# Will this change to a Trainium2 kernel pass its check?

The kernel runs 3 model parts in a row (tinyllama, hgrn, minicpm2) on the 8 cores of one Trainium2 chip. It is written with Tile and Bass and kept as a source tree under src/, which a build step joins into one file. The check builds it, runs it in the instruction-level simulator with the race detector on, and compares the outputs with a reference. The source before the change passes.

## The change

~~~diff
--- a/src/common/arena.py
+++ b/src/common/arena.py
@@ -42,7 +42,7 @@
     "m_down": (H0, [128, 4, 1536], BF16),
     "xt": (X0, [128, 3, 2048], BF16),
     "hT": (H0, [128, 16, 384], BF16),
-    "junk": (RD + 8192, [128, 2048], BF16),
+    "junk": (Y0, [128, 2048], BF16),
     "qk": (Y0, [128, 3, 5, 64], F32),
     "turned": (Y0 + 3840, [128, 3, 5, 64], BF16),
     "v": (Y0 + 5760, [128, 3, 64], BF16),
@@ -116,7 +116,7 @@
     "tu3": (HT + 2464, [128, 96], F32),
     "hid3": (HT + 2848, [128, 4, 24], BF16),
     "tx3": (RBT, [128, 2, 288], BF16),
-    "vexp": (RBT + 1152, [72, 128], BF16),
+    "vexp": (RBT + 1152, [72, 64], BF16),
     "sq3": (Z0, [128, 288], BF16),
     "y2": (Z0, [128, 288], BF16),
     "diag3": (Z0 + 576, [72, 72], BF16),
@@ -126,11 +126,19 @@
     "r3": (Z0 + 928, [24, 4], F32),
     "diag24": (Z0 + 960, [24, 24], F32),
     "rb24": (Z0 + 1056, [128, 2, 24], F32),
+    "low3": (RBT + 1280, [64, 24, 3], F32),
 }
-_ALL = "rx0 rx1 rx2 txr ps ident ones onesf identf half eps parity vec diag rb stat ms rtok txp txw tg th tw tu hid x2 h_gate h_up h_down m_qkv kT"
+_ALL = (
+    "rx0 rx1 rx2 txr ps ident ones onesf identf half eps parity vec diag rb stat ms rtok txp txw tg th tw tu hid x2 "
+    "h_gate h_up h_down m_qkv kT "
+)
 USED = {
-    "first": f"{_ALL} rx3 txs sq xt t_kv t_qkv t_o t_gate t_tail t_up t_down h_yuf h_o m_kraw vraw g0 causal trig own junk ss rs hT qk turned v qkT rope nmx e esum rcp pT x1 hx zf tf zu trail zy ty ts raw2 bias own2 own2g xs xr",
-    "second": f"{_ALL} m_v m_o rx3 m_gate m_up m_down xr trig3 qblk pick x3 h3 sq3 r3 x4 diag24 rb24 qkv3 new3 rope3 knew vexp p3 top3 diag3 pT3 mixT tg3 th3 tw3 tu3 hid3 tx3 y2",
+    "first": _ALL
+    + "rx3 txs sq xt t_kv t_qkv t_o t_gate t_tail t_up t_down h_yuf h_o m_kraw vraw g0 causal trig own junk ss rs hT "
+    "qk turned v qkT rope nmx e esum rcp pT x1 hx zf tf zu trail zy ty ts raw2 bias own2 own2g xs xr ",
+    "second": _ALL
+    + "m_v m_o rx3 m_gate m_up m_down xr trig3 qblk pick x3 h3 sq3 r3 x4 diag24 rb24 qkv3 new3 rope3 knew vexp p3 "
+    "top3 diag3 pT3 mixT low3 tg3 th3 tw3 tu3 hid3 tx3 y2 ",
 }
 BY_DVE = {"first": "", "second": "rows2"}
 def open_all(nc, base, psum):
--- a/src/hgrn/gates.py
+++ b/src/hgrn/gates.py
@@ -13,7 +13,7 @@
     n = TOK[c]
     return k.m.hx[:, 12 * AT[c] + n * b : 12 * AT[c] + n * b + n]
 def gain(k, c, rx, arrived, read):
-    nc, m, s = k.nc, k.m, k.s
+    nc, s = k.nc, k.s
     nc.vector.wait_ge(*arrived)
     nc.vector.wait_ge(s.fA, read)
     for b in range(NB):
--- a/src/minicpm2/attend.py
+++ b/src/minicpm2/attend.py
@@ -3,7 +3,7 @@
 from src.common import stream
 from src.common.arena import BF16, bank
 from src.common.flip import flip
-from src.minicpm2.config import BLK, G, PAIRS, PAST, ROWS
+from src.minicpm2.config import BLK, G, PAIRS, PAST, ROWS, SEQ
 ALU = mybir.AluOpType
 def scores(k, nd, ready):
     nc, m, s = k.nc, k.m, k.s
@@ -54,23 +54,23 @@
     return nd + 1
 def mix(k, nd, turned, expanded):
     nc, m, s = k.nc, k.m, k.s
-    ps = bank(m, nd % 3)[:, 0:ROWS]
+    ps = bank(m, nd % 3)[:, 0 : 6 * SEQ].rearrange("p (b x) -> p b x", x=6)
     nc.tensor.wait_ge(s.m3, 4)
     nc.tensor.wait_ge(s.eD, max(turned, nd - 2))
     nc.tensor.wait_ge(s.eA, expanded)
     nc.tensor.wait_ge(*stream.loaded(k, 13))
-    nc.tensor.matmul(ps, m.vexp[:], m.diag3[:], start=True, stop=False, skip_group_check=True)
-    for j in range(PAIRS):
-        for i in range(BLK):
-            for half in range(2):
-                at = 6 * j + 3 * half
-                out = ps[64 * half : 64 * half + 64, at : at + 3]
-                op = nc.tensor.matmul(out, m.m_v[:, 2 * j + half, i, :], m.pT3[:, i, at : at + 3], start=False, stop=i == BLK - 1, skip_group_check=True)
+    for b in range(SEQ):
+        for i in (0, 2):
+            w = m.m_v[:, b, i : i + 2, :].rearrange("p k e -> p (k e)")
+            nc.tensor.matmul(ps[:, b, :], w, m.pT3[:, i : i + 2, G * b : G * b + G], start=b == i == 0, stop=i == 2, skip_group_check=True)
+            if b == i == 0:
+                nc.tensor.matmul(ps[0:64, :, 0:G], m.vexp[:, 0:64], m.diag3[:], start=False, stop=False, skip_group_check=True)
+        op = nc.tensor.matmul(ps[0:64, b, 0:G], m.m_v[:, b, 4, :], m.pT3[:, 4, G * b : G * b + G], start=False, stop=True, skip_group_check=True)
     op.then_inc(s.fD, 1)
-    view = ps.rearrange("p (j h g) -> p h g j", h=2, g=G)
-    nc.vector.wait_ge(s.fD, nd + 1)
-    for half in range(2):
-        op = nc.vector.tensor_copy(out=m.mixT[:, :, half::2], in_=view[64 * half : 64 * half + 64, half])
-    op.then_inc(s.eD, 1)
+    v = nc.vector
+    v.wait_ge(s.fD, nd + 1)
+    v.tensor_copy(out=m.low3[:], in_=ps[64:128, :, G : 2 * G]).then_inc(s.sm, 1)
+    v.wait_ge(s.sm, 2)
+    v.tensor_tensor(out=m.mixT[:].rearrange("p g b -> p b g"), in0=ps[0:64, :, 0:G], in1=m.low3[:], op=ALU.add).then_inc(s.eD, 1)
     return nd + 1
 
--- a/src/minicpm2/config.py
+++ b/src/minicpm2/config.py
@@ -1,5 +1,5 @@
 ALL = ("core_a", "core_b", "hbm")
-SEQ, PAST, D, FFN = 24, 640, 1536, 3840
+SEQ, PAST, D = 24, 640, 1536
 NB = D // 128
 G, HEAD = 3, 64
 PAIRS, BLK, ROWS = SEQ // 2, PAST // 128, SEQ * G
--- a/src/minicpm2/project.py
+++ b/src/minicpm2/project.py
@@ -42,11 +42,10 @@
         v.tensor_copy(out=place, in_=pt[rows, 0:3, half::2].rearrange("p g j -> p j g"))
         op = v.tensor_copy(out=m.knew[rows, :], in_=pt[rows, 3, half::2])
     op.then_inc(s.eD, 1)
-    ps = bank(m, 3 + na % 3)[0:72, 0:128]
+    ps = bank(m, 3 + na % 3)[0:72, 0:64]
     nc.tensor.wait_ge(s.a3, 2)
     nc.tensor.wait_ge(s.eA, na - 2)
-    for half in range(2):
-        op = nc.tensor.matmul(ps[:, 64 * half : 64 * half + 64], m.pick[:], m.new3[:, 4, :], start=half == 0, stop=half == 1, skip_group_check=True)
+    op = nc.tensor.matmul(ps, m.pick[:], m.new3[:, 4, :], start=True, stop=True)
     op.then_inc(s.fA, 1)
     nc.scalar.wait_ge(s.fA, na + 1)
     nc.scalar.activation(out=m.vexp[:], in_=ps, func=ACTF.Copy).then_inc(s.eA, 1)
--- a/src/tinyllama/config.py
+++ b/src/tinyllama/config.py
@@ -1,7 +1,7 @@
 from src.common.chunks import AT, GROUP, TOK, cols
 ALL = ("core_a", "core_b", "hbm")
 PAIRS = ("core_a", "core_b")
-D, FFN = 2048, 5632
+D = 2048
 NB = D // 128
 PAIRWISE = (*range(0, NB, 2), *range(1, NB, 2))
 HEADS = 4
--- a/src/tinyllama/embed.py
+++ b/src/tinyllama/embed.py
@@ -2,7 +2,6 @@
 from src.common import norm
 from src.common.arena import BF16, EPS, bank
 from src.common.consts import READY
-from src.common.flip import flip
 from src.tinyllama.config import D
 ALU, ACTF = mybir.AluOpType, mybir.ActivationFunctionType
 def pack(k):
@@ -10,34 +9,33 @@
     nc.gpsimd.wait_ge(s.kv, 32)
     for i in range(2):
         nc.gpsimd.tensor_copy(out=m.t_qkv[:, :, 256 + 64 * i : 320 + 64 * i], in_=m.t_kv[:, i]).then_inc(s.kv, 1)
-def block(k, t, nd):
+def run(k, nd):
     nc, m, s = k.nc, k.m, k.s
-    if t == 0:
-        nc.tensor.wait_ge(s.cst, READY)
-        nc.vector.wait_ge(s.g0, 16)
-    nc.scalar.wait_ge(s.xin[t], 16)
-    nc.scalar.wait_ge(s.sq, t)
-    nc.scalar.activation(out=m.junk[:], in_=m.xt[:, t, :], func=ACTF.Square, accum_out=m.ss[:, t : t + 1]).then_inc(s.sq, 1)
-    x = m.xt[:, t, :].rearrange("q (p b) -> q b p", b=16)
-    for half in range(2):
-        n = nd + half
-        pt = bank(m, n % 3, BF16).rearrange("p (b t) -> p b t", b=8)
-        nc.tensor.wait_ge(s.xin[t], 16)
-        if n >= 3:
-            nc.tensor.wait_ge(s.eD, n - 2)
-        flip(k, [(pt[:, i, :], x[:, 8 * half + i, :]) for i in range(8)]).then_inc(s.fD, 1)
-        nc.vector.wait_ge(s.fD, n + 1)
-        gain = m.g0[:, 8 * half : 8 * half + 8].unsqueeze(2).to_broadcast([128, 8, 128])
-        out = m.hT[:, 8 * half : 8 * half + 8, t * 128 : t * 128 + 128]
-        nc.vector.tensor_tensor(out=out, in0=pt, in1=gain, op=ALU.mult).then_inc(s.eD, 1)
-    return nd + 2
-def root(k, t):
-    nc, m, s = k.nc, k.m, k.s
-    ss, one, eighth = m.ss[:, t : t + 1], m.rs[:, t : t + 1], m.rs[:, 3 + t : 4 + t]
-    nc.vector.wait_ge(s.sq, t + 1)
-    nc.vector.tensor_scalar(out=ss, in0=ss, scalar1=1.0 / D, scalar2=EPS, op0=ALU.mult, op1=ALU.add).then_inc(s.ms, 1)
-    nc.gpsimd.wait_ge(s.ms, t + 1)
-    norm.power(k, one, ss).then_inc(s.rstd, 1)
-    nc.gpsimd.wait_ge(s.rstd, 2 * t + 1)
-    nc.gpsimd.tensor_scalar(out=eighth, in0=one, scalar1=0.125, scalar2=None, op0=ALU.mult).then_inc(s.rstd, 1)
+    nc.tensor.wait_ge(s.cst, READY)
+    nc.vector.wait_ge(s.g0, 16)
+    for t in range(3):
+        nc.scalar.wait_ge(s.xin[t], 16)
+        nc.scalar.wait_ge(s.sq, t)
+        nc.scalar.activation(out=m.junk[:], in_=m.xt[:, t, :], func=ACTF.Square, accum_out=m.ss[:, t : t + 1]).then_inc(s.sq, 1)
+        x = m.xt[:, t, :].rearrange("q (p b) -> q b p", b=16)
+        for half in range(2):
+            n = nd + 2 * t + half
+            pt = bank(m, n % 3, BF16).rearrange("p (b t) -> p b t", b=8)
+            nc.tensor.wait_ge(s.xin[t], 16)
+            if n >= 3:
+                nc.tensor.wait_ge(s.eD, n - 2)
+            for i in range(8):
+                op = nc.tensor.transpose(pt[:, i, :], x[:, 8 * half + i, :], m.ident[:])
+            op.then_inc(s.fD, 1)
+            nc.vector.wait_ge(s.fD, n + 1)
+            gain = m.g0[:, 8 * half : 8 * half + 8].unsqueeze(2).to_broadcast([128, 8, 128])
+            out = m.hT[:, 8 * half : 8 * half + 8, t * 128 : t * 128 + 128]
+            nc.vector.tensor_tensor(out=out, in0=pt, in1=gain, op=ALU.mult).then_inc(s.eD, 1)
+    nc.vector.wait_ge(s.sq, 3)
+    nc.vector.tensor_scalar(out=m.ss[:, 0:3], in0=m.ss[:, 0:3], scalar1=1.0 / D, scalar2=EPS, op0=ALU.mult, op1=ALU.add).then_inc(s.ms, 1)
+    nc.gpsimd.wait_ge(s.ms, 1)
+    norm.power(k, m.rs[:, 0:3], m.ss[:, 0:3]).then_inc(s.rstd, 1)
+    nc.gpsimd.wait_ge(s.rstd, 1)
+    nc.gpsimd.tensor_scalar(out=m.rs[:, 3:6], in0=m.rs[:, 0:3], scalar1=0.125, scalar2=None, op0=ALU.mult).then_inc(s.rstd, 1)
+    return nd + 6
 
--- a/src/tinyllama/plan.py
+++ b/src/tinyllama/plan.py
@@ -2,8 +2,8 @@
 from src.common import stream
 from src.common.stream import blocks
 from src.tinyllama.config import FULL
-def x(k, *blocks_of_tokens):
-    for t in blocks_of_tokens:
+def x(k):
+    for t in range(3):
         k.nc.sync.dma_start(out=k.m.xt[:, t, :], in_=k.ins["tinyllama_x"][t * 128 : t * 128 + 128, :]).then_inc(k.s.xin[t], 16)
 def qkv(k):
     m, ins = k.m, k.ins
--- a/src/tinyllama/project.py
+++ b/src/tinyllama/project.py
@@ -17,7 +17,7 @@
     op.then_inc(s.fA, 1)
 def drain(k, t, na):
     nc, s = k.nc, k.s
-    nc.scalar.wait_ge(s.rstd, 2 * t + 2)
+    nc.scalar.wait_ge(s.rstd, 2)
     nc.scalar.wait_ge(s.fA, na + 1)
     _scale(k, t, bank(k.m, 3 + na % 3)).then_inc(s.eA, 1)
     turn(k, t, (s.eA, na + 1))
@@ -30,7 +30,6 @@
             op.then_inc(s.late, 1)
         between(b)
 def scale_late(k, t):
-    k.nc.scalar.wait_ge(k.s.rstd, 2 * t + 2)
     k.nc.scalar.wait_ge(k.s.late, 1)
     _scale(k, t, bank(k.m, 7)).then_inc(k.s.late, 1)
 def _block(k, t, b, ps):
--- a/src/tinyllama/run.py
+++ b/src/tinyllama/run.py
@@ -6,9 +6,8 @@
 def attention(k, n):
     m, s, pool = k.m, k.s, k.nc.gpsimd
     consts.matrices(k)
-    plan.x(k, 0)
+    plan.x(k)
     plan.qkv(k)
-    plan.x(k, 1, 2)
     plan.small(k)
     plan.o(k, (s.fA, 1))
     plan.gate_up(k, 0)
@@ -17,6 +16,7 @@
     plan.gate_up(k, 2, (s.sent[1], 32))
     consts.first(k)
     embed.pack(k)
+    n.d = consts.vectors(k, embed.run(k, 0))
     seen, exped, turned = {}, {}, {}
     def step(u):
         if u < 12:
@@ -31,20 +31,12 @@
         if u >= 3:
             free = (s.mixed, 1 + (u - 3) % 4 // 2) if u >= 11 else (s.late, 2) if u >= 5 else None
             attend.mix(k, u - 3, turned[u - 3], free)
-    n.d = embed.block(k, 0, 0)
-    embed.root(k, 0)
     warm.up(k, 7)
-    project.fill(k, 0, 0, 2)
-    n.d = embed.block(k, 1, n.d)
-    embed.root(k, 1)
-    project.drain(k, 0, 0)
-    project.fill(k, 1, 1, 4)
-    n.d = embed.block(k, 2, n.d)
-    embed.root(k, 2)
-    n.d = seen[0] = project.flip(k, 0, n.d)
-    project.drain(k, 1, 1)
-    n.d = seen[1] = project.flip(k, 1, n.d)
-    n.d = consts.vectors(k, n.d)
+    for t in range(2):
+        project.fill(k, t, t, 2 * t + 2)
+    for t in range(2):
+        project.drain(k, t, t)
+        n.d = seen[t] = project.flip(k, t, n.d)
     n.a = 2
     project.fill_late(k, 2, 6, lambda b: step(b // 4) if b % 4 == 3 else None)
     for u in range(4, 15):
~~~

## Review

The diff moves junk to Y0, narrows vexp, adds low3 at RBT + 1280, rewrites the MiniCPM2 mix and the TinyLlama embed. Which byte ranges does src/common/arena.py give to Y0 and RBT, and which tiles share them?

~~~text
$ cat -n src/common/arena.py | sed -n '1,80p'
1	from types import SimpleNamespace
2	from concourse import mybir
3	F32, BF16 = mybir.dt.float32, mybir.dt.bfloat16
4	EPS = 1e-6
5	RA, RB, RC, RD = (24576 * i for i in range(4))
6	RAT, RBT, RDT = RA + 23040, RB + 23040, RD + 15360
7	RXS = 4
8	RX = (0, 8192, 12288, 20480, 24576)
9	RX0 = 4 * 24576
10	TXR = RX0 + RX[RXS]
11	X0 = TXR + 9216
12	H0 = X0 + 12288
13	Y0 = H0 + 15360
14	W0 = Y0 + 12288
15	E0 = W0 + 16384
16	C0 = E0 + 8448
17	Z0 = C0 + 13952
18	BYTES = Z0 + 1280
19	HT, WT = H0 + 12288, W0 + 13312
20	TABLE = {
21	    **{f"rx{i}": (RX0 + RX[i], [128, (RX[i + 1] - RX[i]) // 2], BF16) for i in range(RXS)},
22	    "txr": (TXR, [128, 4608], BF16),
23	    "t_qkv": (RA, [128, 16, 384], BF16),
24	    "t_o": (RA + 12288, [128, 16, 256], BF16),
25	    "t_gate": (RB, [128, 16, 640], BF16),
26	    "t_tail": (RB + 20480, [128, 16, 128], BF16),
27	    "t_up": (RC, [128, 16, 640], BF16),
28	    "t_kv": (RD, [128, 2, 16, 64], BF16),
29	    "t_down": (RD, [128, 6, 2048], BF16),
30	    "h_yuf": (RA, [128, 3, 12, 192], BF16),
31	    "h_o": (RA + 13824, [96, 2, 1536], BF16),
32	    "h_gate": (RB, [128, 12, 512], BF16),
33	    "h_up": (Y0, [128, 12, 512], BF16),
34	    "h_down": (X0, [128, 4, 1536], BF16),
35	    "m_kraw": (H0, [128, 24, 5, 64], BF16),
36	    "m_qkv": (RB + 15360, [128, 12, 320], BF16),
37	    "kT": (RC, [128, 12, 640], BF16),
38	    "m_o": (RC + 15360, [64, 3, 1536], BF16),
39	    "m_v": (RD, [128, 24, 5, 64], BF16),
40	    "m_gate": (RA, [128, 12, 480], BF16),
41	    "m_up": (RA + 11520, [128, 12, 480], BF16),
42	    "m_down": (H0, [128, 4, 1536], BF16),
43	    "xt": (X0, [128, 3, 2048], BF16),
44	    "hT": (H0, [128, 16, 384], BF16),
45	    "junk": (RD + 8192, [128, 2048], BF16),
46	    "qk": (Y0, [128, 3, 5, 64], F32),
47	    "turned": (Y0 + 3840, [128, 3, 5, 64], BF16),
48	    "v": (Y0 + 5760, [128, 3, 64], BF16),
49	    "qkT": (Y0 + 6144, [128, 3, 384], BF16),
50	    "e": (Y0 + 8448, [128, 3, 384], BF16),
51	    "rope": (W0, [128, 2, 4, 160], F32),
52	    "own": (W0 + 5120, [128, 3, 256], BF16),
53	    "pT": (W0 + 7168, [128, 3, 384], BF16),
54	    "hid": (W0, [128, 6, 384], BF16),
55	    "tg": (W0 + 4608, [128, 2, 256], F32),
56	    "th": (W0 + 6656, [128, 2, 256], F32),
57	    "tw": (W0 + 8704, [128, 2, 256], F32),
58	    "tu": (W0 + 10752, [128, 2, 256], F32),
59	    "x1": (W0 + 13312, [128, 2, 384], F32),
60	    "hx": (RDT, [128, 12 * 384], BF16),
61	    "zf": (W0, [96, 2, 256], F32),
62	    "tf": (W0 + 2048, [96, 2, 256], F32),
63	    "zu": (W0 + 4096, [96, 2, 256], F32),
64	    "trail": (W0 + 6144, [96, 2, 384], F32),
65	    "zy": (W0 + 9216, [96, 2, 256], F32),
66	    "ty": (W0 + 11264, [96, 2, 256], F32),
67	    "ts": (RAT, [96, 2, 384], BF16),
68	    "raw2": (E0, [128, 576], BF16),
69	    "own2": (E0 + 1152, [128, 576], F32),
70	    "own2g": (E0 + 3456, [128, 576], F32),
71	    "x2": (E0 + 5760, [128, 576], F32),
72	    "xs": (E0 + 8064, [128, 3, 24], F32),
73	    "ident": (C0, [128, 128], BF16),
74	    "ones": (C0 + 256, [128, 128], BF16),
75	    "causal": (C0 + 512, [128, 128], BF16),
76	    "identf": (C0 + 768, [128, 128], F32),
77	    "onesf": (C0 + 1280, [128, 128], F32),
78	    "half": (C0 + 1792, [128, 1], F32),
79	    "eps": (C0 + 1824, [128, 1], F32),
80	    "parity": (C0 + 1856, [8, 2], F32),
~~~

Lines 1 to 80 and the diff place junk at Y0, 4096 bytes by its shape, over qk and the first 256 bytes of turned, with h_up also at Y0. By lines 5 to 6 and the diff, low3 starts at RB + 24320 and holds 288 bytes, so it ends at RB + 24608, 32 bytes past RC where kT begins (line 37). Hazards: that overlap, the count of s.sm, junk over qk, rstd and ms counts, stale PSUM accumulation. Where are sm, ms, rstd and sq used across src/?

~~~text
$ grep -rnE '\bs\.(sm|ms|rstd|sq|late|g0|cst)\b|"sm"|\bsm\b' src
src/minicpm2/attend.py:31:    op.then_inc(s.sm, 1)
src/minicpm2/attend.py:32:    v.wait_ge(s.sm, 1)
src/common/consts.py:20:    m, pool, cst = k.m, k.nc.gpsimd, k.s.cst
src/common/consts.py:37:    nc.scalar.dma_start(out=m.g0[:], in_=k.ins["tinyllama_g_a"][:].rearrange("(p k) -> p k", p=128)).then_inc(s.g0, 16)
src/common/sems.py:10:    *("tn", "ta", "m3", "a3", "p3", "sm", "trig3", "sent3", "sent4", "sentx"),
src/tinyllama/project.py:20:    nc.scalar.wait_ge(s.rstd, 2 * t + 2)
src/tinyllama/project.py:30:            op.then_inc(s.late, 1)
src/tinyllama/project.py:33:    k.nc.scalar.wait_ge(k.s.rstd, 2 * t + 2)
src/tinyllama/project.py:34:    k.nc.scalar.wait_ge(k.s.late, 1)
src/tinyllama/project.py:35:    _scale(k, t, bank(k.m, 7)).then_inc(k.s.late, 1)
src/tinyllama/run.py:32:            free = (s.mixed, 1 + (u - 3) % 4 // 2) if u >= 11 else (s.late, 2) if u >= 5 else None
src/tinyllama/run.py:55:            project.turn(k, 2, (s.late, 2))
src/tinyllama/embed.py:16:        nc.tensor.wait_ge(s.cst, READY)
src/tinyllama/embed.py:17:        nc.vector.wait_ge(s.g0, 16)
src/tinyllama/embed.py:19:    nc.scalar.wait_ge(s.sq, t)
src/tinyllama/embed.py:20:    nc.scalar.activation(out=m.junk[:], in_=m.xt[:, t, :], func=ACTF.Square, accum_out=m.ss[:, t : t + 1]).then_inc(s.sq, 1)
src/tinyllama/embed.py:37:    nc.vector.wait_ge(s.sq, t + 1)
src/tinyllama/embed.py:38:    nc.vector.tensor_scalar(out=ss, in0=ss, scalar1=1.0 / D, scalar2=EPS, op0=ALU.mult, op1=ALU.add).then_inc(s.ms, 1)
src/tinyllama/embed.py:39:    nc.gpsimd.wait_ge(s.ms, t + 1)
src/tinyllama/embed.py:40:    norm.power(k, one, ss).then_inc(s.rstd, 1)
src/tinyllama/embed.py:41:    nc.gpsimd.wait_ge(s.rstd, 2 * t + 1)
src/tinyllama/embed.py:42:    nc.gpsimd.tensor_scalar(out=eighth, in0=one, scalar1=0.125, scalar2=None, op0=ALU.mult).then_inc(s.rstd, 1)
~~~

How does src/minicpm2/attend.py order the reads of kT, the softmax, pT3 and the mix, on which engines and with which waits, in the version before the change?

~~~text
$ cat -n src/minicpm2/attend.py | sed -n '1,78p'
1	from concourse import mybir
2	from src.common import softmax as softmax_
3	from src.common import stream
4	from src.common.arena import BF16, bank
5	from src.common.flip import flip
6	from src.minicpm2.config import BLK, G, PAIRS, PAST, ROWS
7	ALU = mybir.AluOpType
8	def scores(k, nd, ready):
9	    nc, m, s = k.nc, k.m, k.s
10	    for w in ready:
11	        nc.tensor.wait_ge(*w)
12	    q = lambda j: m.qblk[:, 72 * j : 72 * j + 72]
13	    nc.tensor.wait_ge(s.eD, nd - 2)
14	    for j in range(PAIRS):
15	        op = nc.tensor.matmul(bank(m, nd % 3)[0:ROWS, 0:512], q(j), m.kT[:, j, 0:512], start=j == 0, stop=j == PAIRS - 1)
16	    op.then_inc(s.fD, 1)
17	    rest = bank(m, (nd + 1) % 3)
18	    nc.tensor.wait_ge(s.eD, nd - 1)
19	    for j in range(PAIRS):
20	        nc.tensor.matmul(rest[0:ROWS, 0:128], q(j), m.kT[:, j, 512:], start=j == 0, stop=False, skip_group_check=True)
21	        op = nc.tensor.matmul(rest[0:ROWS, 128:129], q(j), m.knew[:, j : j + 1], start=False, stop=j == PAIRS - 1, skip_group_check=True)
22	    op.then_inc(s.fD, 1)
23	    return nd + 2
24	def softmax(k, nd):
25	    nc, m, s = k.nc, k.m, k.s
26	    v, top = nc.vector, m.top3
27	    parts = ((bank(m, nd % 3)[0:ROWS, 0:512], m.p3[:, 0:512]), (bank(m, (nd + 1) % 3)[0:ROWS, 0:129], m.p3[:, 512:]))
28	    for i, (ps, _) in enumerate(parts):
29	        v.wait_ge(s.fD, nd + i + 1)
30	        op = softmax_.top(k, top[:, i : i + 1], ps)
31	    op.then_inc(s.sm, 1)
32	    v.wait_ge(s.sm, 1)
33	    softmax_.top(k, top[:, 2:3], top[:, 0:2], negate=True).then_inc(s.m3, 1)
34	    nc.scalar.wait_ge(s.m3, 2)
35	    for i, (ps, p) in enumerate(parts):
36	        op = softmax_.exps(k, p, ps, top[:, 2:3], top[:, 3 + i : 4 + i])
37	    op.then_inc(s.a3, 1)
38	    v.wait_ge(s.a3, 3)
39	    v.tensor_tensor(out=top[:, 5:6], in0=top[:, 3:4], in1=top[:, 4:5], op=ALU.add).then_inc(s.eD, 1)
40	    v.wait_ge(s.eD, nd + 1)
41	    v.reciprocal(out=top[:, 6:7], in_=top[:, 5:6]).then_inc(s.eD, 1)
42	    v.wait_ge(s.eD, nd + 2)
43	    softmax_.divide(k, v, m.p3[:, 0:PAST], top[:, 6:7]).then_inc(s.m3, 1)
44	    new = m.p3[:, PAST : PAST + 1].to_broadcast([ROWS, ROWS])
45	    v.scalar_tensor_tensor(out=m.diag3[:], in0=m.ident[0:ROWS, 0:ROWS], scalar=top[:, 6:7], in1=new, op0=ALU.mult, op1=ALU.mult).then_inc(s.m3, 1)
46	def turn(k, nd):
47	    nc, m, s = k.nc, k.m, k.s
48	    pt = bank(m, nd % 3, BF16)[:, 0 : BLK * ROWS].rearrange("p (k r) -> p k r", k=BLK)
49	    nc.tensor.wait_ge(s.m3, 3)
50	    nc.tensor.wait_ge(s.eD, nd - 2)
51	    flip(k, [(pt[:, i, :], m.p3[:, 128 * i : 128 * i + 128]) for i in range(BLK)], ROWS).then_inc(s.fD, 1)
52	    nc.vector.wait_ge(s.fD, nd + 1)
53	    nc.vector.tensor_copy(out=m.pT3[:], in_=pt).then_inc(s.eD, 1)
54	    return nd + 1
55	def mix(k, nd, turned, expanded):
56	    nc, m, s = k.nc, k.m, k.s
57	    ps = bank(m, nd % 3)[:, 0:ROWS]
58	    nc.tensor.wait_ge(s.m3, 4)
59	    nc.tensor.wait_ge(s.eD, max(turned, nd - 2))
60	    nc.tensor.wait_ge(s.eA, expanded)
61	    nc.tensor.wait_ge(*stream.loaded(k, 13))
62	    nc.tensor.matmul(ps, m.vexp[:], m.diag3[:], start=True, stop=False, skip_group_check=True)
63	    for j in range(PAIRS):
64	        for i in range(BLK):
65	            for half in range(2):
66	                at = 6 * j + 3 * half
67	                out = ps[64 * half : 64 * half + 64, at : at + 3]
68	                op = nc.tensor.matmul(out, m.m_v[:, 2 * j + half, i, :], m.pT3[:, i, at : at + 3], start=False, stop=i == BLK - 1, skip_group_check=True)
69	    op.then_inc(s.fD, 1)
70	    view = ps.rearrange("p (j h g) -> p h g j", h=2, g=G)
71	    nc.vector.wait_ge(s.fD, nd + 1)
72	    for half in range(2):
73	        op = nc.vector.tensor_copy(out=m.mixT[:, :, half::2], in_=view[64 * half : 64 * half + 64, half])
74	    op.then_inc(s.eD, 1)
75	    return nd + 1
~~~

Lines 31 and 32 of attend.py hold the increment and wait of sm; embed.py and project.py hold those of ms, rstd and sq, so the lists agree with the diff. The 32 bytes shared by low3 and kT remain. Where are kT, vexp and mix used in src/?

~~~text
$ grep -rnE '\bkT\b|USED|BY_DVE|open_all|sems\.|qblk|vexp|mix\(|m3\b' src
src/main.py:13:    k = SimpleNamespace(nc=nc, tc=tc, ins=ins, pid=nc.sync.partition_id(), pid_act=nc.scalar.partition_id(), s=sems.open_all(tc))
src/main.py:17:        k.m = arena.open_all(nc, base, psum)
src/minicpm2/feed.py:15:    ready = [(s.m3, 5), stream.loaded(k, 15), stream.loaded(k, 16)]
src/minicpm2/feed.py:18:    nc.vector.memset(m.hid3[0:32, 3, :], 0.0).then_inc(s.m3, 1)
src/minicpm2/feed.py:20:    return ffn.thin_sums(k, nd, 4, lambda i: m.hid3[:, i, :], weights, m.tx3[:, 0], [(s.m3, 7), stream.loaded(k, 17)], (s.sent3, 16))
src/minicpm2/project.py:9:    nc.tensor.wait_ge(s.m3, 1)
src/minicpm2/project.py:41:        place = m.qblk[rows, 3 * half : 3 * half + 78 * PAIRS].rearrange("p (j x) -> p j x", x=78)[:, :, 0:3]
src/minicpm2/project.py:52:    nc.scalar.activation(out=m.vexp[:], in_=ps, func=ACTF.Copy).then_inc(s.eA, 1)
src/minicpm2/enter.py:8:    k.nc.gpsimd.memset(k.m.qblk[:], 0.0).then_inc(k.s.p3, 1)
src/minicpm2/enter.py:33:    v.tensor_tensor(out=blocks(m.h3), in0=blocks(x), in1=gain, op=ALU.mult).then_inc(s.m3, 1)
src/minicpm2/enter.py:49:    v.tensor_scalar(out=m.diag24[:], in0=m.identf[0:24, 0:24], scalar1=m.r3[:, 1:2], scalar2=None, op0=ALU.mult).then_inc(s.m3, 1)
src/minicpm2/enter.py:52:    nc.tensor.wait_ge(s.m3, 6)
src/minicpm2/attend.py:12:    q = lambda j: m.qblk[:, 72 * j : 72 * j + 72]
src/minicpm2/attend.py:15:        op = nc.tensor.matmul(bank(m, nd % 3)[0:ROWS, 0:512], q(j), m.kT[:, j, 0:512], start=j == 0, stop=j == PAIRS - 1)
src/minicpm2/attend.py:20:        nc.tensor.matmul(rest[0:ROWS, 0:128], q(j), m.kT[:, j, 512:], start=j == 0, stop=False, skip_group_check=True)
src/minicpm2/attend.py:33:    softmax_.top(k, top[:, 2:3], top[:, 0:2], negate=True).then_inc(s.m3, 1)
src/minicpm2/attend.py:34:    nc.scalar.wait_ge(s.m3, 2)
src/minicpm2/attend.py:43:    softmax_.divide(k, v, m.p3[:, 0:PAST], top[:, 6:7]).then_inc(s.m3, 1)
src/minicpm2/attend.py:45:    v.scalar_tensor_tensor(out=m.diag3[:], in0=m.ident[0:ROWS, 0:ROWS], scalar=top[:, 6:7], in1=new, op0=ALU.mult, op1=ALU.mult).then_inc(s.m3, 1)
src/minicpm2/attend.py:49:    nc.tensor.wait_ge(s.m3, 3)
src/minicpm2/attend.py:55:def mix(k, nd, turned, expanded):
src/minicpm2/attend.py:58:    nc.tensor.wait_ge(s.m3, 4)
src/minicpm2/attend.py:62:    nc.tensor.matmul(ps, m.vexp[:], m.diag3[:], start=True, stop=False, skip_group_check=True)
src/minicpm2/keys.py:15:    nc.scalar.activation(out=m.kT[:, j, :], in_=pt, func=ACTF.Copy).then_inc(s.eA, 1)
src/schedule.py:96:    n.d = attend.mix(k, n.d, n.d, expanded)
src/common/section.py:2:from src.common.arena import BY_DVE, USED
src/common/section.py:11:            used = USED[name].split() + (BY_DVE[name].split() if engine is nc.vector else [])
src/common/arena.py:37:    "kT": (RC, [128, 12, 640], BF16),
src/common/arena.py:108:    "qblk": (WT, [128, 940], BF16),
src/common/arena.py:119:    "vexp": (RBT + 1152, [72, 128], BF16),
src/common/arena.py:130:_ALL = "rx0 rx1 rx2 txr ps ident ones onesf identf half eps parity vec diag rb stat ms rtok txp txw tg th tw tu hid x2 h_gate h_up h_down m_qkv kT"
src/common/arena.py:131:USED = {
src/common/arena.py:133:    "second": f"{_ALL} m_v m_o rx3 m_gate m_up m_down xr trig3 qblk pick x3 h3 sq3 r3 x4 diag24 rb24 qkv3 new3 rope3 knew vexp p3 top3 diag3 pT3 mixT tg3 th3 tw3 tu3 hid3 tx3 y2",
src/common/arena.py:135:BY_DVE = {"first": "", "second": "rows2"}
src/common/arena.py:136:def open_all(nc, base, psum):
src/common/sems.py:10:    *("tn", "ta", "m3", "a3", "p3", "sm", "trig3", "sent3", "sent4", "sentx"),
src/common/sems.py:13:def open_all(tc):
src/tinyllama/run.py:33:            attend.mix(k, u - 3, turned[u - 3], free)
src/tinyllama/attend.py:48:def mix(k, u, turned, taken):
~~~

The new mix sets start on the first matmul over six columns and leaves the other columns with start false, so the meaning of start and stop flags for a partial write of a PSUM bank decides the values. Which pages under docs describe start, stop and the accumulate bits?

~~~text
$ grep -rnE 'start ?= ?(True|False)|start flag|accumulat|2 ?KB zero|zero region' docs
(library or docs, not printed)
~~~

Docs 06-advanced-details.md line 154 and 02-psum.md lines 13 and 14 say that start clears the bits of the whole bank for the quadrants written, which suits the new mix. The grep pointed to docs/trainium-docs/memories/02-psum.md lines 105 to 111 for start and stop. What do these lines say of columns never written since start, and of writes to part of the partitions?

~~~text
$ cat -n docs/trainium-docs/memories/02-psum.md | sed -n '100,160p'
(library or docs, not printed)
~~~

By 02-psum.md lines 111, 112 and 129, a start clears bits and leaves unwritten data alone, and a later matmul without start overwrites where the bit is clear and adds where it is set; the group rule of the simulator remains open. The change moves consts.vectors ahead of the fills: what does it wait on and increment, and on which engines?

~~~text
$ cat -n src/common/consts.py | sed -n '1,80p'
1	from concourse import mybir
2	from src.common.arena import BF16, EPS, bank
3	ALU = mybir.AluOpType
4	NEG = -(2.0**100)
5	READY = 10
6	VEC = {
7	    "tinyllama_g_m": (0, 2),
8	    "hgrn_g_a": (2, 12),
9	    "hgrn_b_u": (14, 2),
10	    "hgrn_b_f": (16, 2),
11	    "hgrn_b_o": (18, 3),
12	    "hgrn_g_m": (21, 3),
13	    "minicpm2_g_a": (24, 12),
14	    "minicpm2_g_m": (36, 12),
15	}
16	def column(k, key, j, rows=128):
17	    at = VEC[key][0] + j
18	    return k.m.vec[0:rows, at : at + 1]
19	def matrices(k):
20	    m, pool, cst = k.m, k.nc.gpsimd, k.s.cst
21	    pool.memset(m.vraw[:], 0.0).then_inc(k.s.vz, 1)
22	    zero = m.rb[:, 0:128]
23	    for out, value in ((m.ones[:], 1.0), (zero, 0.0), (m.onesf[:], 1.0), (m.half[:], -0.5), (m.eps[:], EPS)):
24	        pool.memset(out, value).then_inc(cst, 1)
25	    pool.wait_ge(cst, 5)
26	    for out, in_, op, fill in ((m.ident, m.ones[:], ALU.is_equal, 0.0), (m.causal, zero, ALU.is_ge, NEG), (m.identf, m.onesf[:], ALU.is_equal, 0.0)):
27	        pool.affine_select(out=out[:], in_=in_, pattern=[[-1, 128]], compare_op=op, fill=fill, base=0, channel_multiplier=1).then_inc(cst, 1)
28	    pool.wait_ge(cst, 8)
29	    for h in range(2):
30	        a = m.identf[0:8, h:8:2]
31	        pool.tensor_tensor(out=m.diag[0:8, h, 0:2], in0=a[:, 0:2], in1=a[:, 2:4], op=ALU.add).then_inc(k.s.vz, 1)
32	    pool.wait_ge(k.s.vz, 3)
33	    for h in range(2):
34	        pool.tensor_tensor(out=m.parity[:, h : h + 1], in0=m.diag[0:8, h, 0:1], in1=m.diag[0:8, h, 1:2], op=ALU.add).then_inc(cst, 1)
35	def first(k):
36	    nc, m, s = k.nc, k.m, k.s
37	    nc.scalar.dma_start(out=m.g0[:], in_=k.ins["tinyllama_g_a"][:].rearrange("(p k) -> p k", p=128)).then_inc(s.g0, 16)
38	    nc.scalar.wait_ge(s.vz, 1)
39	    for key, (row, rows) in VEC.items():
40	        v = k.ins[key]
41	        nc.scalar.dma_start(out=m.vraw[row : row + rows, 0 : v.shape[0] // rows], in_=v[:].rearrange("(r n) -> r n", r=rows)).then_inc(s.vin, 16)
42	def vectors(k, nd):
43	    nc, m, s = k.nc, k.m, k.s
44	    nc.tensor.wait_ge(s.vin, 16 * len(VEC))
45	    nc.tensor.wait_ge(s.eD, nd - 2)
46	    pt = bank(m, nd % 3, BF16)[:, 0:64]
47	    nc.tensor.transpose(pt, m.vraw[:], m.ident[0:64, 0:64]).then_inc(s.fD, 1)
48	    nc.vector.wait_ge(s.fD, nd + 1)
49	    nc.vector.tensor_copy(out=m.vec[:], in_=pt).then_inc(s.eD, 1)
50	    return nd + 1
~~~

In src/tinyllama/run.py before the change, in which order do plan, consts, embed, project and step run?

~~~text
$ cat -n src/tinyllama/run.py | sed -n '1,75p'
1	from src.common import consts, exchange, pipeline, warm
2	from src.common.chunks import TOK, scaled
3	from src.common.steps import root, spread, sums
4	from src.tinyllama import attend, close, embed, feed, mix, plan, project
5	from src.tinyllama.config import D
6	def attention(k, n):
7	    m, s, pool = k.m, k.s, k.nc.gpsimd
8	    consts.matrices(k)
9	    plan.x(k, 0)
10	    plan.qkv(k)
11	    plan.x(k, 1, 2)
12	    plan.small(k)
13	    plan.o(k, (s.fA, 1))
14	    plan.gate_up(k, 0)
15	    plan.gate_up(k, 1)
16	    plan.tail(k, (s.sent[1], 16))
17	    plan.gate_up(k, 2, (s.sent[1], 32))
18	    consts.first(k)
19	    embed.pack(k)
20	    seen, exped, turned = {}, {}, {}
21	    def step(u):
22	        if u < 12:
23	            n.a = exped[u] = attend.scores(k, u, n.a, seen[u // 4], turned.get(u - 3))
24	        if 1 <= u < 13:
25	            attend.weigh(k, u - 1, exped[u - 1])
26	        if 2 <= u < 14:
27	            on_d = u % 2 == 0
28	            attend.turn(k, u - 2, n.d if on_d else n.a)
29	            n.d, n.a = n.d + on_d, n.a + (not on_d)
30	            turned[u - 2] = (s.eD, n.d) if on_d else (s.eA, n.a)
31	        if u >= 3:
32	            free = (s.mixed, 1 + (u - 3) % 4 // 2) if u >= 11 else (s.late, 2) if u >= 5 else None
33	            attend.mix(k, u - 3, turned[u - 3], free)
34	    n.d = embed.block(k, 0, 0)
35	    embed.root(k, 0)
36	    warm.up(k, 7)
37	    project.fill(k, 0, 0, 2)
38	    n.d = embed.block(k, 1, n.d)
39	    embed.root(k, 1)
40	    project.drain(k, 0, 0)
41	    project.fill(k, 1, 1, 4)
42	    n.d = embed.block(k, 2, n.d)
43	    embed.root(k, 2)
44	    n.d = seen[0] = project.flip(k, 0, n.d)
45	    project.drain(k, 1, 1)
46	    n.d = seen[1] = project.flip(k, 1, n.d)
47	    n.d = consts.vectors(k, n.d)
48	    n.a = 2
49	    project.fill_late(k, 2, 6, lambda b: step(b // 4) if b % 4 == 3 else None)
50	    for u in range(4, 15):
51	        step(u)
52	        if u == 4:
53	            project.scale_late(k, 2)
54	        if u == 5:
55	            project.turn(k, 2, (s.late, 2))
56	        if u == 6:
57	            n.d = seen[2] = project.flip(k, 2, n.d)
58	        if u in (8, 10):
59	            j = u // 2 - 4
60	            attend.collect(k, u - 2, 0, (j,))
61	            pool.wait_ge(s.mixed, j + 1)
62	            exchange.gather_half(k, 0, j, m.txp[:, TOK[0] * j : TOK[0] * j + TOK[0]], s.sent[0])
63	    attend.collect(k, 12, 1)
64	    pool.wait_ge(s.mixed, 3)
65	    exchange.gather(k, 1, m.txp[:, scaled(1, 2)], s.sent[1])
66	    warm.up(k, 5, (s.mixed, 3))
67	def mixed(k, n):
68	    s, pool = k.s, k.nc.gpsimd
69	    for c in range(2):
70	        n.d = mix.run(k, c, n.d, exchange.view(k, c, 2 * TOK[c]), exchange.arrived(k, c), (32, 16)[c])
71	        for j in () if c else range(2):
72	            pool.wait_ge(s.pay, 1 + j)
73	            exchange.gather_half(k, 2, j, k.m.txp[:, TOK[0] * j : TOK[0] * j + TOK[0]], s.sent[0])
74	        if c:
75	            pool.wait_ge(s.pay, 3)
~~~

The vectors lines 42 to 50 wait on vin 128 and eD nd - 2, and consts.first, called before them, issues the vin loads on the scalar queue, so the move opens no cycle there. drain and scale_late lose or change their rstd wait. In src/tinyllama/project.py, which engines write qk and turned, which waits precede them, and how do fill, flip and fill_late count fA, eA, fD and eD?

~~~text
$ cat -n src/tinyllama/project.py | sed -n '1,80p'
1	from concourse import mybir
2	from src.common import rope
3	from src.common.arena import BF16, bank
4	from src.tinyllama.config import HEADS, NB
5	ACTF = mybir.ActivationFunctionType
6	def fill(k, t, na, seen):
7	    nc, m, s = k.nc, k.m, k.s
8	    nc.tensor.wait_ge(s.eD, seen)
9	    if na >= 3:
10	        nc.tensor.wait_ge(s.eA, na - 2)
11	    for b in range(NB):
12	        if t == 0 and b % 4 == 0:
13	            nc.tensor.wait_ge(s.q[b // 4], 16)
14	        if t == 0 and b == 0:
15	            nc.tensor.wait_ge(s.kv, 34)
16	        op = _block(k, t, b, bank(m, 3 + na % 3))
17	    op.then_inc(s.fA, 1)
18	def drain(k, t, na):
19	    nc, s = k.nc, k.s
20	    nc.scalar.wait_ge(s.rstd, 2 * t + 2)
21	    nc.scalar.wait_ge(s.fA, na + 1)
22	    _scale(k, t, bank(k.m, 3 + na % 3)).then_inc(s.eA, 1)
23	    turn(k, t, (s.eA, na + 1))
24	def fill_late(k, t, seen, between):
25	    nc, m, s = k.nc, k.m, k.s
26	    nc.tensor.wait_ge(s.eD, seen)
27	    for b in range(NB):
28	        op = _block(k, t, b, bank(m, 7))
29	        if b == NB - 1:
30	            op.then_inc(s.late, 1)
31	        between(b)
32	def scale_late(k, t):
33	    k.nc.scalar.wait_ge(k.s.rstd, 2 * t + 2)
34	    k.nc.scalar.wait_ge(k.s.late, 1)
35	    _scale(k, t, bank(k.m, 7)).then_inc(k.s.late, 1)
36	def _block(k, t, b, ps):
37	    m = k.m
38	    return k.nc.tensor.matmul(ps[:, 0:384], m.hT[:, b, t * 128 : t * 128 + 128], m.t_qkv[:, b, :], start=b == 0, stop=b == NB - 1, skip_group_check=True)
39	def _scale(k, t, ps):
40	    m, act = k.m, k.nc.scalar
41	    flat = m.qk[:, t].rearrange("p h e -> p (h e)")
42	    act.activation(out=flat[:, 0:256], in_=ps[:, 0:256], func=ACTF.Copy, scale=m.rs[:, 3 + t : 4 + t])
43	    act.activation(out=flat[:, 256:320], in_=ps[:, 256:320], func=ACTF.Copy, scale=m.rs[:, t : t + 1])
44	    return act.activation(out=m.v[:, t, :], in_=ps[:, 320:384], func=ACTF.Copy, scale=m.rs[:, t : t + 1])
45	def turn(k, t, scaled):
46	    nc, m, s = k.nc, k.m, k.s
47	    nc.vector.wait_ge(s.trig, 32)
48	    nc.vector.wait_ge(*scaled)
49	    rope.turn(k, m.turned[:, t], m.qk[:, t], m.trig[:, 0, t], m.trig[:, 1, t], m.rope[:, t % 2], s.rope, 3 * t)
50	def flip(k, t, nd):
51	    nc, m, s = k.nc, k.m, k.s
52	    pt = bank(m, nd % 3, BF16)[:, 0:384].rearrange("p (j t) -> p j t", j=3)
53	    nc.tensor.wait_ge(s.rope, 3 * t + 3)
54	    nc.tensor.wait_ge(s.eD, nd - 2)
55	    for j in range(2):
56	        nc.tensor.transpose(pt[:, j, :], m.turned[:, t, 2 * j : 2 * j + 2, :].rearrange("p h e -> p (h e)"), m.ident[:])
57	    for half in range(2):
58	        op = nc.tensor.transpose(pt[64 * half : 64 * half + 64, 2, :], m.turned[:, t, HEADS, :], m.ident[:])
59	    op.then_inc(s.fD, 1)
60	    nc.vector.wait_ge(s.fD, nd + 1)
61	    nc.vector.tensor_copy(out=m.qkT[:, :, t * 128 : t * 128 + 128], in_=pt).then_inc(s.eD, 1)
62	    return nd + 1
~~~

The grep pointed to src/schedule.py line 96 for the call of mix. How do the lines from 80 on order project, scores, softmax, turn and mix of MiniCPM2, and what runs on TensorE and VectorE after mix?

~~~text
$ cat -n src/schedule.py | sed -n '80,125p'
80	    fill(0, 1)
81	    n.d, n.a = enter.run(k, n.d, n.a, 0)
82	    exchange.let_go(k, 12)
83	    drain(0, 1)
84	    n.d = project.qkv(k, n.d, 9)
85	    fill(2, 3)
86	    n.d, n.a = project.flip(k, n.d, n.a, 12)
87	    flipped, expanded = n.d, n.a
88	    drain(2, 3)
89	    scored = n.d
90	    n.d = attend.scores(k, n.d, [(s.eD, flipped), (s.eA, n.at["turned"])])
91	    fill(4, 5)
92	    attend.softmax(k, scored)
93	    n.d = attend.turn(k, n.d)
94	    drain(4, 5)
95	    fill(6)
96	    n.d = attend.mix(k, n.d, n.d, expanded)
97	    fill(7)
98	    n.d = feed.output(k, n.d, n.d)
99	    drain(6, 7)
100	    pool.wait_ge(s.eD, n.d)
101	    exchange.gather(k, 13, k.m.tx3[:, 1], s.sent4)
102	    hgrn.down(k, n, 0, 48)
103	    hgrn.send_parts(k, n, 0)
104	    def down_late(na):
105	        n.a = na
106	        hgrn.down(k, n, 1, 16)
107	        return n.a
108	    n.d, n.a = enter.run(k, n.d, n.a, 1, down_late)
109	    exchange.let_go(k, 13)
110	    hgrn.send_parts(k, n, 1)
111	    n.d = feed.hidden(k, n.d, n.a)
112	    pool.wait_ge(s.eD, n.d)
113	    exchange.gather(k, 14, k.m.tx3[:, 0], s.sent3)
114	    hgrn.closed(k, n, 0, y1)
115	    hgrn.closed(k, n, 1, y1)
116	    n.d = feed.close(k, n.d)
117	def settle(k):
118	    s, pool = k.s, k.nc.gpsimd
119	    for sem, v in (
120	        *zip(s.arr, (96, 64, 64, 48)),
121	        *zip(s.free, (80, 48, 48, 48)),
122	        *((x, 48) for x in s.stat),
123	        *zip(s.sent, (96, 64)),
124	        *((x, 16) for x in s.half),
125	        *zip(s.sentr, (64, 32)),
~~~

02-psum.md up to line 160 did not show the group rule of the simulator. What do the next lines say of skip_group_check?

~~~text
$ cat -n docs/trainium-docs/memories/02-psum.md | sed -n '160,215p'
(library or docs, not printed)
~~~

By 02-psum.md line 169, a matmul with skip_group_check=True is exempt from the simulator's group check and does not open a group. warm.up now runs after all six groups of eight transposes and vectors. Which bank does warm.up write and on what does it wait?

~~~text
$ grep -rnE . src/common/warm.py
1:from src.common.arena import bank
2:def up(k, n, free=None):
3:    m = k.m
4:    if free:
5:        k.nc.tensor.wait_ge(*free)
6:    for _ in range(n):
7:        k.nc.tensor.matmul(bank(m, 7), m.ident[:], m.ones[:].unsqueeze(1).to_broadcast([128, 4, 128]), start=True, stop=True, skip_group_check=True)
~~~

warm.py line 7 writes bank 7 and gives a three-dimensional rhs to a flat out, so that shape form has a precedent. Outside the diff, no printed line showed a three-dimensional out with a flat rhs, so that form stays open but likely accepted. Does the check on the changed kernel pass?

## Verdict

1. The change moves junk to Y0, adds low3, merges mix matmuls and issues one root for three token blocks.
2. Weightiest risk: low3 starts at RB + 23040 + 1280 and holds 24*3*4 = 288 bytes, so it ends at RB + 24608, 32 bytes into kT at RB + 24576. The kT reads (attend.py 15, 20) come no later on TensorE than the matmuls with the fD increments (lines 16, 22), which softmax line 29 awaits on VectorE before mix; keys.py 15 writes kT before the scores (eA, schedule.py 90). No kT use follows, so the overlap is harmless.
3. The s.sm increments: one in softmax, awaited at line 32, then one in mix, awaited at 2; both on VectorE.
4. The first mix matmul starts across all four quadrants, clearing the whole bank's bits; later writes overwrite clear columns and add to set ones. The group check is skipped. Columns 0:3 of rows 0:64 and 3:6 of rows 64:128 carry the sums.
5. junk covers qk and part of turned. drain waits rstd 2, behind ms 1 and sq 3, so all squares precede qk; turned follows eA.
6. scale_late keeps that order, since ScalarE passed rstd 2 in drain. rs columns are complete then.
7. vectors waits on vin, issued earlier on ScalarE, and eD 4, which frees bank 0; fills wait eD 2 and 4. No cycle appears.
8. Open: the three-dimensional out against flat diag3, likely accepted, as warm.py 7 mixes shapes the other way.

Forecast: passes.

## The check

~~~text
tile_stack_tinyllama_hgrn_minicpm2.py: 43 modules, 1795 lines
Relative error of output 0 in the simulator: 4.100e-03
Relative error of output 1 in the simulator: 5.721e-03
Relative error of output 2 in the simulator: 5.610e-03
1 passed
~~~

## What the pass rests on

The kernel passed with output errors of 4.100e-03, 5.721e-03 and 5.610e-03, so the verdict held and the shape form left open was accepted. The wait on rstd 2 in drain is now ScalarE's only rstd wait, as scale_late lost its own. Does the check fail when that wait is gone, and with which message?

The wait for rstd 2 in drain orders the two Pool writes of rs (reciprocal root and eighth) before the ScalarE reads in _scale, and the reads of scale_late follow it in ScalarE's program order. Without it, ScalarE waits on fA 1 from TensorE, and the fills wait on eD 2, eD 4, the loads and kv 34, all of which come before the Pool root or stand apart from it. Nothing then orders Pool's writes of rs with the reads in drain, so the race detector should report them.

~~~diff
--- a/src/tinyllama/project.py
+++ b/src/tinyllama/project.py
@@ -17,7 +17,6 @@
     op.then_inc(s.fA, 1)
 def drain(k, t, na):
     nc, s = k.nc, k.s
-    nc.scalar.wait_ge(s.rstd, 2)
     nc.scalar.wait_ge(s.fA, na + 1)
     _scale(k, t, bank(k.m, 3 + na % 3)).then_inc(s.eA, 1)
     turn(k, t, (s.eA, na + 1))
~~~

Data race: the race detector should raise RaceCondition on rs between a Pool write in embed.run or norm.power and a ScalarE activation in _scale of src/tinyllama/project.py, lines 42 to 44 before the change.

~~~text
tile_stack_tinyllama_hgrn_minicpm2.py: 43 modules, 1794 lines
E   concourse.bass_interp.WorkerRaceCondition: Worker process crashed during simulation: 1 (exit code 1), 2 (exit code 1), 3 (exit code 1), 4 (exit code 1), 5 (exit code 1), 6 (exit code 1), 7 (exit code 1), 8 (exit code 1)
E   Worker 1 raised bass_rust.RaceCondition: Single-core race (core 0)
E   READ(timed_kernel/rs_166) without proper synchronization with prior op WRITE(timed_kernel/rs_166) which is Pool instruction #22, but this READ is only synchronized with Pool instructions through #20.
E   Prior Instruction I-361 :  PL TensorScalarPtr wait:S[rstd]>=1 out=[dt.float32@timed_kernel/rs_166_set+3:[[8, 128], [1, 3]]] in=[dt.float32@timed_kernel/rs_166_set:[[8, 128], [1, 3]], 0.125] op0=AluOpType.mult reverse0=False op1=AluOpType.bypass reverse1=False apply_transpose=False is_tensor_scalar_addr=False is_scalar_tensor_tensor=False is_tensor_tensor_scan=False negate_second_output=False  update:S[rstd]++1 layer=timed_kernel
E   Current Instruction I-414 : ACT Activation wait:S[fA]>=1 out=[dt.float32@timed_kernel/qk_126_set:[[960, 128], [1, 256]]] in=[dt.float32@banks_set+1536:[[4096, 128], [1, 256]], 0, dt.float32@timed_kernel/rs_166_set+3:[[8, 128], [1, 1]], 0] func=ActivationFunctionType.Copy  layer=timed_kernel
E   Prior WRITE AP: PhysicalAccessPattern(ap=[[8, 128], [1, 3]], offset=3, dtype=dt.float32, dynamic_ap_info=None, memref='timed_kernel/rs_166', memsetref='timed_kernel/rs_166_set', shape_register=None, bass_ap=None)
E   Current READ AP: PhysicalAccessPattern(ap=[[8, 128], [1, 1]], offset=3, dtype=dt.float32, dynamic_ap_info=None, memref='timed_kernel/rs_166', memsetref='timed_kernel/rs_166_set', shape_register=None, bass_ap=None)
E   Shadow view of prior WRITE:154
E   Shadow view of current READ:181
E   Prior Instruction Traceback:
E     File "test_sim_stack_tinyllama_hgrn_minicpm2.py", line 1161, in test_tile_stack_tinyllama_hgrn_minicpm2
E       _rtest()
E     File "test_sim_stack_tinyllama_hgrn_minicpm2.py", line 867, in test_tile_stack_tinyllama_hgrn_minicpm2
E       _ret = tile_stack_tinyllama_hgrn_minicpm2_kernel(tc, ins, outs)
E     File "src/main.py:18, in tile_stack_tinyllama_hgrn_minicpm2_kernel
E       schedule__run(k, y0, y1, outs)
E     File "src/schedule.py:134, in schedule__run
E       schedule__mixers(k, n, y0)
E     File "src/schedule.py:37, in schedule__mixers
E       tinyllama_run__attention(k, n)
E     File "src/tinyllama/run.py:19, in tinyllama_run__attention
E       n.d = common_consts__vectors(k, tinyllama_embed__run(k, 0))
E     File "src/tinyllama/embed.py:39, in tinyllama_embed__run
E       nc.gpsimd.tensor_scalar(out=m.rs[:, 3:6], in0=m.rs[:, 0:3], scalar1=0.125, scalar2=None, op0=tinyllama_embed__ALU.mult).then_inc(s.rstd, 1)
E   Current Instruction Traceback:
E     File "test_sim_stack_tinyllama_hgrn_minicpm2.py", line 1161, in test_tile_stack_tinyllama_hgrn_minicpm2
E       _rtest()
E     File "test_sim_stack_tinyllama_hgrn_minicpm2.py", line 867, in test_tile_stack_tinyllama_hgrn_minicpm2
E       _ret = tile_stack_tinyllama_hgrn_minicpm2_kernel(tc, ins, outs)
E     File "src/main.py:18, in tile_stack_tinyllama_hgrn_minicpm2_kernel
E       schedule__run(k, y0, y1, outs)
E     File "src/schedule.py:134, in schedule__run
E       schedule__mixers(k, n, y0)
E     File "src/schedule.py:37, in schedule__mixers
E       tinyllama_run__attention(k, n)
E     File "src/tinyllama/run.py:38, in tinyllama_run__attention
E       tinyllama_project__drain(k, t, t)
E     File "src/tinyllama/project.py:21, in tinyllama_project__drain
E       tinyllama_project___scale(k, t, common_arena__bank(k.m, 3 + na % 3)).then_inc(s.eA, 1)
E     File "src/tinyllama/project.py:40, in tinyllama_project___scale
E       act.activation(out=flat[:, 0:256], in_=ps[:, 0:256], func=tinyllama_project__ACTF.Copy, scale=m.rs[:, 3 + t : 4 + t])
E   caused by RuntimeError: in instruction I-414: OpDebugInfo(OpDebugInfoData { op_name: None, tensorizer_id: None, filename: Some("tile_stack_tinyllama_hgrn_minicpm2.py"), lineno: Some(1486), bass_funcname: Some("tinyllama_project___scale"), kernel_name: Some("test_tile_stack_tinyllama_hgrn_minicpm2:timed_kernel"), 
E   (The other workers' errors are in this exception's `raised`, and on stderr.)
1 failed
~~~

## Why

In the changed kernel, embed.run writes rs on Pool in two instructions, each adding one to rstd, and drain in src/tinyllama/project.py makes ScalarE wait for rstd 2 before _scale reads rs. scale_late lost its own rstd wait, but its reads follow both drains in ScalarE's program order. With the wait in drain removed, worker 1 raised RaceCondition: the read of rs at project.py line 40 was synchronized with Pool instructions through #20, while the write at embed.py line 39 was #22. The runs do not isolate low3 over kT, the count of sm, junk at Y0 or the single start in mix.

In the source before the change and in the version that passed, drain's reads of rs followed a wait on the rstd count reached by the 0.125 scaling of those columns; without that wait, the changed kernel failed.

Read before the verdict: src/common/arena.py:1-80, src/minicpm2/attend.py:1-78, docs/trainium-docs/memories/02-psum.md:100-160, src/common/consts.py:1-80, src/tinyllama/run.py:1-75, src/tinyllama/project.py:1-80, src/schedule.py:80-125, docs/trainium-docs/memories/02-psum.md:160-215.
